# Will this change to a Trainium2 kernel pass its check?

The kernel runs 3 model parts in a row (ast, sdxl, stablelm) on the 8 cores of one Trainium2 chip. It is written with Tile and Bass and kept as a source tree under src/, which a build step joins into one file. The check builds it, runs it in the instruction-level simulator with the race detector on, and compares the outputs with a reference. The source before the change passes.

## The change

~~~diff
--- a/src/ast/attention.py
+++ b/src/ast/attention.py
@@ -1,4 +1,5 @@
 from src.ast.config import CHUNKS, EPS, HEADS, NORM_BANKS, PIECES
+from src.common.consts import zero_row
 from src.common.mlp import Norm, share
 from src.common.qkv import GROUPS, Split, kqv
 from src.common.residual import project, seed
@@ -6,6 +7,7 @@
     cols = p.cols
     g, b = (lambda c, key=key: p.early.get((key, i), c) for key in ("g_a", "b_a"))
     share(k, p, Norm(EPS, g, b, NORM_BANKS, GROUPS), x, filler, buffer=p.hTq)
+    p.ones = zero_row(k, p.Q) if i else 0
     k.warm(1, k.arena.banks[5])
     kqv(k, p, Split(f"ast{i}", HEADS, CHUNKS, bias=lambda b: cols.by_layer("b_kq", i, b), warm=2), after_own)
 def out(k, p, i):
--- a/src/ast/layer.py
+++ b/src/ast/layer.py
@@ -2,7 +2,7 @@
 from src.ast.config import HEADS, LAYERS, WIDTH
 from src.ast.mlp import mlp
 from src.common.attend import attend
-from src.common.consts import clear_qk, ones_row, zero_row
+from src.common.consts import clear_qk, ones_row
 from src.common.dims import HEAD, OWN
 from src.common.norm import measure
 from src.sdxl import memory
@@ -24,11 +24,10 @@
         ones_row(k, p.K, rest)
     for i in range(LAYERS):
         x = p.x_in if i == 0 else p.x
-        p.ones = zero_row(k, p.Q) if i else 0
         if i == 0:
             qkv(k, p, i, x, warm, first_steps)
         else:
-            qkv(k, p, i, x, lambda: (memory.turn(k, sdxl), k.warm(5, k.arena.banks[1])))
+            qkv(k, p, i, x, lambda: (memory.turn(k, sdxl), k.warm(2, k.arena.banks[2])))
         v_bias = lambda u, i=i: p.cols.by_layer("b_v", i, u)[:HEAD]
         attend(k, p, HEADS, window=(22, 27)[i], v_bias=v_bias)
         out(k, p, i)
@@ -38,7 +37,7 @@
             mlp(k, p, i, False, warm, clear_rest, between={12: more_loads})
         else:
             between = {3 * (n + 1): stage for n, stage in enumerate(stages)}
-            mlp(k, p, i, True, lambda: memory.keys_values(k, sdxl), lambda: memory.send(k, sdxl), between)
+            mlp(k, p, i, True, warm, between=between, before=dict(die=lambda: memory.make(k, sdxl)))
 def gather(k, p, y0_all):
     tally, mark = p.x_mark
     tally.wait(k.nc.gpsimd, mark)
--- a/src/ast/mlp.py
+++ b/src/ast/mlp.py
@@ -4,7 +4,7 @@
 from src.common.residual import accumulate, settle
 SDXL_WRAP = 512
 GROUPS = (((0,), None), ((1,), "pair"), ((2, 3), "die"))
-def mlp(k, p, i, last, filler, after_share=None, between={}):
+def mlp(k, p, i, last, filler, after_share=None, between={}, before={}):
     cols = p.cols
     norm = Norm(EPS, lambda c: cols.get(("g_m", i), c), lambda c: cols.get(("b_m", i), c), NORM_BANKS, GROUPS)
     c = Mlp(
@@ -21,7 +21,7 @@
     share(k, p, norm, p.x, filler)
     if after_share:
         after_share()
-    hidden(k, p, c, between)
+    hidden(k, p, c, between, before)
     marks = others(k, p, i, lambda: seeds(k, p, c, PIECES, k.arena.banks[4:6]))
     own(k, p, i, marks, p.y0 if last else p.x, cuts=(SDXL_WRAP,) if last else ())
 def terms(k, p, i, slot, at, cols):
--- a/src/common/arena.py
+++ b/src/common/arena.py
@@ -7,6 +7,7 @@
     cols=(256, 1024),
     wide=(1280, 9216),
     x=(10496, 5120),
+    memT=(15616, 4096),
     b_down=(15616, 2560),
     xn=(20736, 2560),
     hT=(23296, 1920),
@@ -46,7 +47,6 @@
     Vs=(27776, 2560),
     Vc=(35840, 3840),
     mem=(57600, 4096),
-    memT=(62208, 4096),
     q2=(7680, 3840),
     PTc=(39680, 3840),
     mix_tok=(27904, 2560),
--- a/src/common/mlp.py
+++ b/src/common/mlp.py
@@ -36,7 +36,7 @@
     tally, mark = p.x_mark
     tally.wait(k.nc.vector, mark)
     return [seed(k, bank, n, (0, p.x[:, at : at + n], c.wide[1][:, at : at + n])) for (_, _, at, n), bank in zip(pieces, banks)]
-def hidden(k, p, c, between={}):
+def hidden(k, p, c, between={}, before={}):
     nc, banks = k.nc, k.arena.banks
     unit, p.hid_marks = 0, {}
     names = ("gate", "up") if c.gated else ("up",)
@@ -57,6 +57,8 @@
             if n == len(p.h_ready) - 1:
                 together[m, i] = k.pe.tick(ins)
     for slots, got in c.groups:
+        if got in before:
+            before[got]()
         if got:
             tally, mark = p.got[got]
             tally.wait(nc.tensor, mark)
--- a/src/schedule.py
+++ b/src/schedule.py
@@ -37,7 +37,7 @@
         k.norm.start(k)
         memory.constants(k, s)
         def warm():
-            k.warm(10, k.arena.banks[5])
+            k.warm(8, k.arena.banks[2])
         def more_loads():
             s.cols.load(nc.sync)
             q.cols.load(nc.sync)
--- a/src/sdxl/cross_attention.py
+++ b/src/sdxl/cross_attention.py
@@ -7,7 +7,7 @@
 def queries(k, p, between):
     nc, cols = k.nc, p.cols
     g, b = (lambda c: cols.get("g_c", c)), (lambda c: cols.get("b_c", c))
-    ready = layer_norm(k, p.x, EPS, NORM_BANKS, g, b, filler=lambda: k.warm(10, k.arena.banks[5]))
+    ready = layer_norm(k, p.x, EPS, NORM_BANKS, g, b, filler=lambda: k.warm(8, k.arena.banks[5]))
     k.warm(1, k.arena.banks[5])
     for half, bank in enumerate(k.arena.banks[0:2]):
         w = k.stream.use(f"sdxl_cq{half}")
--- a/src/sdxl/layer.py
+++ b/src/sdxl/layer.py
@@ -1,5 +1,4 @@
 from src.common.attend import attend
-from src.common.consts import zero_row
 from src.common.dims import OWN
 from src.sdxl import memory
 from src.sdxl.config import HEADS
@@ -8,7 +7,6 @@
 from src.sdxl.self_attention import out, qkv
 def attention(k, p, y0, x_mark, gather):
     p.x_mark = x_mark
-    p.ones = zero_row(k, p.Q)
     qkv(k, p, y0)
     gather()
     attend(k, p, HEADS, window=39, before=lambda: memory.spread_values(k, p), gelu=False)
--- a/src/sdxl/memory.py
+++ b/src/sdxl/memory.py
@@ -18,7 +18,7 @@
     nc, banks = k.nc, k.arena.banks
     k.loaded("mem", nc.tensor)
     for h in range(2):
-        bank = banks[4 + h]
+        bank = banks[h]
         bank.claim(nc.tensor)
         out = bank.ap.bitcast(BF16)
         for j in range(8):
@@ -29,11 +29,12 @@
         k.act.tick(nc.scalar.copy(dst, out.rearrange("p (c m) -> p c m", c=8)))
         bank.give(k.act)
     p.memT_mark = k.act.at
-def keys_values(k, p):
+def make(k, p):
     keys(k, p)
     values(k, p)
+    send(k, p)
 def keys(k, p):
-    nc, bank = k.nc, k.arena.banks[4]
+    nc, bank = k.nc, k.arena.banks[6]
     w = k.stream.use("sdxl_ck")
     k.act.wait(nc.tensor, p.memT_mark)
     bank.claim(nc.tensor)
@@ -49,7 +50,7 @@
     k.act.tick(nc.scalar.copy(p.k_own[: OWN_KV - P, 1, :], bank.ap[: OWN_KV - P, MEM : 2 * MEM]))
     bank.give(k.act)
 def values(k, p):
-    nc, bank = k.nc, k.arena.banks[5]
+    nc, bank = k.nc, k.arena.banks[7]
     w = k.stream.use("sdxl_cv")
     bank.claim(nc.tensor)
     for c in range(MEM_CHUNKS):
--- a/src/sdxl/mlp.py
+++ b/src/sdxl/mlp.py
@@ -29,7 +29,7 @@
     tally, mark = p.got["past"]
     tally.wait(k.nc.gpsimd, mark)
     k.stream.ahead = 4
-    share(k, p, norm, p.x, lambda: k.warm(10, k.arena.banks[5]))
+    share(k, p, norm, p.x, lambda: k.warm(8, k.arena.banks[5]))
     after_share()
     hidden(k, p, c)
     k.stream.ahead = 5
--- a/src/sdxl/plan.py
+++ b/src/sdxl/plan.py
@@ -35,7 +35,7 @@
         self.maxima = ast.maxima
         self.mixT = a.shared("mixT", [P, 3 * UNIT], BF16, tag="sdxl_mixT")
         self.mem = a.shared("mem", [MEM, MEM_CHUNKS * P], BF16)
-        self.memT = a.shared("memT", [P, MEM_CHUNKS, MEM], BF16)
+        self.memT = a.kept("memT", [P, MEM_CHUNKS, MEM], BF16)
         self.k_own = a.kept("kvc", [P, 2, MEM], BF16, tag="k_own")
         self.v_own = a.put("v_own", [MEM, OWN_KV], BF16, KEPT + KEPT_PLAN["kvc"][0] + 512)
         self.KTc = a.shared("KTc", [P, CHUNKS, MEM], BF16)
--- a/src/sdxl/self_attention.py
+++ b/src/sdxl/self_attention.py
@@ -1,3 +1,4 @@
+from src.common.consts import zero_row
 from src.common.mlp import Norm, share
 from src.common.qkv import GROUPS, Split, kqv
 from src.common.residual import project, seed
@@ -14,7 +15,8 @@
         targets=lambda b: [b, b + 6] if b < 4 else [b],
         again=2,
     )
-    share(k, p, norm, y0, lambda: k.warm(10, k.arena.banks[1]), buffer=p.hTq)
+    share(k, p, norm, y0, lambda: k.warm(9, k.arena.banks[1]), buffer=p.hTq)
+    p.ones = zero_row(k, p.Q)
     k.warm(1, k.arena.banks[5])
     k.stream.window(13, p.got["die_a"])
     kqv(k, p, Split("sdxl", HEADS, CHUNKS))
~~~

## Review

The diff moves memT from the shared plan to offset 15616 of the kept plan, beside b_down with the same offset. This look, taken from the arena.py hunk, asks which tiles lie at bytes 15616 to 19712 of the kept plan, and how kept, shared and put place and order tiles.

~~~text
$ cat -n src/common/arena.py | sed -n '1,80p'
1	from src.common.dims import BANK, BF16, F32, P
2	from src.common.tally import Slot
3	RING = 91 * 1024
4	KEPT = RING
5	KEPT_PLAN = dict(
6	    ident=(0, 256),
7	    cols=(256, 1024),
8	    wide=(1280, 9216),
9	    x=(10496, 5120),
10	    b_down=(15616, 2560),
11	    xn=(20736, 2560),
12	    hT=(23296, 1920),
13	    mix_in=(25216, 1920),
14	    stats=(27136, 192),
15	    small=(27328, 64),
16	    nm2=(27392, 64),
17	    nmb=(27456, 64),
18	    recs=(27520, 64),
19	    onehot=(27584, 1024),
20	    nmc=(28608, 64),
21	    nmcT=(28672, 1152),
22	    kvc=(29824, 832),
23	    lm_tables=(30656, 512),
24	    lm_cos=(31168, 384),
25	    lm_sin=(31840, 384),
26	    lm_masks=(32512, 512),
27	    idle=(33024, 1024),
28	    lm_shift=(34048, 32),
29	    token=(34112, 64),
30	)
31	KEPT_BYTES = 34176
32	SHARED = KEPT + KEPT_BYTES
33	SHARED_PLAN = dict(
34	    Q=(0, 3840),
35	    K=(3840, 7680),
36	    V=(11520, 3968),
37	    PT0=(15488, 4608),
38	    PT1=(20096, 4608),
39	    mixT=(24704, 2304),
40	    mixn0=(27008, 384),
41	    mixn1=(27392, 384),
42	    ast_hT=(49920, 4608),
43	    sdxl_hTq=(54528, 7680),
44	    scratch=(30336, 2304),
45	    KTc=(33280, 2560),
46	    Vs=(27776, 2560),
47	    Vc=(35840, 3840),
48	    mem=(57600, 4096),
49	    memT=(62208, 4096),
50	    q2=(7680, 3840),
51	    PTc=(39680, 3840),
52	    mix_tok=(27904, 2560),
53	    hT_all=(49920, 7680),
54	    sdxl_part=(21760, 7680),
55	    ast_hid=(39680, 4608),
56	    ast_part=(44288, 4608),
57	    ast_sums=(62208, 4608),
58	    sums_in=(39680, 10240),
59	    hid=(57600, 7680),
60	    act0=(65280, 768),
61	    act1=(66048, 768),
62	    lm_hT=(0, 3840),
63	    lm_xres=(3840, 2048),
64	    lm_K=(5888, 3072),
65	    lm_V=(8960, 2112),
66	    lm_K_far=(11520, 3072),
67	    lm_V_far=(14592, 2112),
68	    lm_Q=(16704, 3072),
69	    lm_wv=(29440, 10240),
70	    lm_t0=(39680, 768),
71	    lm_t1=(40448, 768),
72	    lm_spun0=(41216, 768),
73	    lm_spun1=(41984, 768),
74	    lm_PT0=(42752, 1344),
75	    lm_PT1=(44096, 1344),
76	    lm_mixT=(45440, 1536),
77	    lm_y=(46976, 2048),
78	    lm_mix_all=(49920, 6144),
79	    lm_tail=(57600, 2048),
80	    lm_raw_k=(57600, 1536),
~~~

The plan puts memT at 15616 to 19712 (15616 + 4096), over b_down at 15616 to 18176 (15616 + 2560), and below xn at 20736; old shared memT at 62208 overlapped ast_sums. How kept and shared place tiles lies past line 80. This look asks what Arena does when kept and shared are called: does it order overlapping tiles?

~~~text
$ cat -n src/common/arena.py | sed -n '80,150p'
80	    lm_raw_k=(57600, 1536),
81	    lm_raw_q=(59136, 1536),
82	    lm_vT=(60672, 1536),
83	    lm_mix=(62208, 2048),
84	    lm_x_odd=(64256, 2560),
85	)
86	SHARED_BYTES = 66816
87	TOTAL = SHARED + SHARED_BYTES
88	class Arena:
89	    def __init__(self, nc):
90	        self.nc = nc
91	        base = nc.alloc_sbuf_tensor("arena", [P, TOTAL // 4], F32)
92	        self.start = nc.sbuf_base - TOTAL if nc.sbuf_base >= TOTAL else 0
93	        self.base = base
94	        self.placed = []
95	        self.ring = self.put("ring", [P, RING // 2], BF16, 0)
96	        self.psum = nc.alloc_psum_tensor("psum", [P, 8, BANK], F32)
97	        self.banks = [Slot(self.psum[:, i, :]) for i in range(8)]
98	    def put(self, name, shape, dtype, offset):
99	        t = self.nc.alloc_sbuf_tensor_at(name, list(shape), dtype, offset=self.start + offset)
100	        self.placed.append(t)
101	        return t
102	    def kept(self, name, shape, dtype, tag=None):
103	        off, size = KEPT_PLAN[name]
104	        return self._fit(tag or name, shape, dtype, KEPT + off, size)
105	    def shared(self, name, shape, dtype, tag=None):
106	        off, size = SHARED_PLAN[name]
107	        return self._fit(tag or name, shape, dtype, SHARED + off, size)
108	    def _fit(self, name, shape, dtype, offset, size):
109	        need = (2 if dtype == BF16 else 4)
110	        for n in shape[1:]:
111	            need *= n
112	        assert need <= size, (name, shape, need, size)
113	        return self.put(name, shape, dtype, offset)
~~~

The answer is that kept and shared place a tile at a fixed offset through _fit and put (lines 98 to 113). Hazard one is memT written by memory.turn while b_down bytes 15616 to 18176 are live. Who places, loads, reads or writes b_down, memT, k_own and v_own in src/?

~~~text
$ grep -rnE 'b_down|memT|mem_mark|k_own|v_own|p\.mem\b|15616|KEPT_PLAN' src
src/sdxl/layer.py:16:    p.load_wide(k, ("b_co", "b_down"))
src/sdxl/mlp.py:24:        wide=("sdxl_b_down", p.wide_of("b_down")),
src/sdxl/plan.py:1:from src.common.arena import KEPT, KEPT_PLAN, SHARED, SHARED_PLAN
src/sdxl/plan.py:8:WIDE_KEYS = ("b_o", "b_co", "b_down")
src/sdxl/plan.py:32:        self.b_down = a.kept("b_down", [OWN, WIDTH], BF16)
src/sdxl/plan.py:38:        self.memT = a.shared("memT", [P, MEM_CHUNKS, MEM], BF16)
src/sdxl/plan.py:39:        self.k_own = a.kept("kvc", [P, 2, MEM], BF16, tag="k_own")
src/sdxl/plan.py:40:        self.v_own = a.put("v_own", [MEM, OWN_KV], BF16, KEPT + KEPT_PLAN["kvc"][0] + 512)
src/sdxl/plan.py:57:        return self.b_down[:] if key == "b_down" else self.wide[:, WIDE_KEYS.index(key), :]
src/sdxl/plan.py:60:        return Columns(k, "sdxl", KEPT + KEPT_PLAN["cols"][0] + 480, parts, SHARED + SHARED_PLAN["scratch"][0] + 512)
src/sdxl/memory.py:26:            ins = nc.tensor.transpose(out[:, j * P : (j + 1) * P], p.mem[:, c * P : (c + 1) * P], k.ident[:])
src/sdxl/memory.py:28:        dst = p.memT[:, 8 * h : 8 * h + 8, :]
src/sdxl/memory.py:31:    p.memT_mark = k.act.at
src/sdxl/memory.py:38:    k.act.wait(nc.tensor, p.memT_mark)
src/sdxl/memory.py:43:                bank.ap[:rows, col : col + MEM], lhsT=w[:, c, col : col + rows], rhs=p.memT[:, c, :], start=c == 0, stop=c == MEM_CHUNKS - 1
src/sdxl/memory.py:48:    k.act.tick(nc.scalar.copy(p.k_own[:, 0, :], bank.ap[:, :MEM]))
src/sdxl/memory.py:49:    k.act.tick(nc.scalar.copy(p.k_own[: OWN_KV - P, 1, :], bank.ap[: OWN_KV - P, MEM : 2 * MEM]))
src/sdxl/memory.py:56:        ins = nc.tensor.matmul(bank.ap[:, :OWN_KV], lhsT=p.memT[:, c, :], rhs=w[:, c, :], start=c == 0, stop=c == MEM_CHUNKS - 1)
src/sdxl/memory.py:60:    k.act.tick(nc.scalar.copy(p.v_own[:], bank.ap[:, :OWN_KV]))
src/sdxl/memory.py:62:    p.v_own_mark = k.act.at
src/sdxl/memory.py:66:    k.act.wait(k.nc.gpsimd, p.v_own_mark)
src/sdxl/memory.py:79:        out.append((p.k_own[s % P : s % P + n, s // P, :], p.KTc[g % P : g % P + n, g // P, :]))
src/sdxl/memory.py:82:    return [(p.v_own[:], p.Vs[:, OWN_KV * me : OWN_KV * (me + 1)])]
src/common/arena.py:5:KEPT_PLAN = dict(
src/common/arena.py:10:    b_down=(15616, 2560),
src/common/arena.py:49:    memT=(62208, 4096),
src/common/arena.py:103:        off, size = KEPT_PLAN[name]
src/ast/mlp.py:16:        wide=(f"b_down{i}", p.wide_of("b_down", i)),
src/ast/plan.py:3:from src.common.arena import KEPT, KEPT_PLAN, SHARED, SHARED_PLAN
src/ast/plan.py:10:WIDE_KEYS = ("b_o", "b_down")
src/ast/plan.py:14:    return Columns(k, "ast_early", KEPT + KEPT_PLAN["cols"][0], parts, SHARED + SHARED_PLAN["scratch"][0])
src/ast/plan.py:20:    return Columns(k, "ast", KEPT + KEPT_PLAN["cols"][0] + 96, parts, SHARED + SHARED_PLAN["scratch"][0] + 256)
src/ast/plan.py:33:        self.y0 = a.put("ast_y0", [OWN, WIDTH], BF16, KEPT + KEPT_PLAN["x"][0] + 3072)
src/stablelm/plan.py:2:from src.common.arena import KEPT, KEPT_PLAN, SHARED, SHARED_PLAN
src/stablelm/plan.py:59:        return Columns(k, "lm", KEPT + KEPT_PLAN["cols"][0] + 832, parts, SHARED + SHARED_PLAN["scratch"][0] + 768)
~~~

In src/, sdxl/plan.py:32 places b_down and layer.py:16 loads it; memT is written at memory.py:28 and read at 43 and 56; ast_y0 lies at x + 3072 = 13568, its width unread. Hazard two: banks 0 and 1 in turn, 6 and 7 in make. Which waits and counts order memory.py's steps, and what does send block on?

~~~text
$ cat -n src/sdxl/memory.py | sed -n '1,80p'
1	from src.common.dims import BF16, HEAD, P
2	from src.sdxl.config import MEM, MEM_CHUNKS, OWN_KV
3	def constants(k, p):
4	    nc = k.nc
5	    def pool(emit):
6	        k.pool.wait(nc.gpsimd, k.pool.at)
7	        k.pool.tick(emit())
8	    pool(lambda: nc.gpsimd.memset(p.Vc[:, :, HEAD], 1.0))
9	    pool(lambda: nc.gpsimd.memset(p.nmcT[:], 0.0))
10	    pool(lambda: nc.gpsimd.tensor_copy(p.onehot[:], k.ident[:, 0:4].unsqueeze(2).to_broadcast([P, 4, P])))
11	def clear_q2(k, p):
12	    nc = k.nc
13	    k.pe.wait(nc.gpsimd, k.pe.at)
14	    for side, rows in ((0, slice(HEAD, P)), (1, slice(0, HEAD))):
15	        k.pool.wait(nc.gpsimd, k.pool.at)
16	        k.pool.tick(nc.gpsimd.memset(p.q2[rows, :, side, :], 0.0))
17	def turn(k, p):
18	    nc, banks = k.nc, k.arena.banks
19	    k.loaded("mem", nc.tensor)
20	    for h in range(2):
21	        bank = banks[4 + h]
22	        bank.claim(nc.tensor)
23	        out = bank.ap.bitcast(BF16)
24	        for j in range(8):
25	            c = 8 * h + j
26	            ins = nc.tensor.transpose(out[:, j * P : (j + 1) * P], p.mem[:, c * P : (c + 1) * P], k.ident[:])
27	        k.pe.wait(nc.scalar, k.pe.tick(ins))
28	        dst = p.memT[:, 8 * h : 8 * h + 8, :]
29	        k.act.tick(nc.scalar.copy(dst, out.rearrange("p (c m) -> p c m", c=8)))
30	        bank.give(k.act)
31	    p.memT_mark = k.act.at
32	def keys_values(k, p):
33	    keys(k, p)
34	    values(k, p)
35	def keys(k, p):
36	    nc, bank = k.nc, k.arena.banks[4]
37	    w = k.stream.use("sdxl_ck")
38	    k.act.wait(nc.tensor, p.memT_mark)
39	    bank.claim(nc.tensor)
40	    for rows, col in ((P, 0), (OWN_KV - P, P)):
41	        for c in range(MEM_CHUNKS):
42	            ins = nc.tensor.matmul(
43	                bank.ap[:rows, col : col + MEM], lhsT=w[:, c, col : col + rows], rhs=p.memT[:, c, :], start=c == 0, stop=c == MEM_CHUNKS - 1
44	            )
45	    m = k.pe.tick(ins)
46	    k.stream.release("sdxl_ck", m)
47	    k.pe.wait(nc.scalar, m)
48	    k.act.tick(nc.scalar.copy(p.k_own[:, 0, :], bank.ap[:, :MEM]))
49	    k.act.tick(nc.scalar.copy(p.k_own[: OWN_KV - P, 1, :], bank.ap[: OWN_KV - P, MEM : 2 * MEM]))
50	    bank.give(k.act)
51	def values(k, p):
52	    nc, bank = k.nc, k.arena.banks[5]
53	    w = k.stream.use("sdxl_cv")
54	    bank.claim(nc.tensor)
55	    for c in range(MEM_CHUNKS):
56	        ins = nc.tensor.matmul(bank.ap[:, :OWN_KV], lhsT=p.memT[:, c, :], rhs=w[:, c, :], start=c == 0, stop=c == MEM_CHUNKS - 1)
57	    m = k.pe.tick(ins)
58	    k.stream.release("sdxl_cv", m)
59	    k.pe.wait(nc.scalar, m)
60	    k.act.tick(nc.scalar.copy(p.v_own[:], bank.ap[:, :OWN_KV]))
61	    bank.give(k.act)
62	    p.v_own_mark = k.act.at
63	def send(k, p):
64	    tally, mark = p.got["die"]
65	    tally.wait(k.nc.gpsimd, mark)
66	    k.act.wait(k.nc.gpsimd, p.v_own_mark)
67	    k.exchange.send("memory", lambda me, to: key_moves(p, me) + value_moves(p, me))
68	    p.got["memory"] = k.exchange.got("memory")
69	def cuts(start, count, *steps):
70	    edges = {0, count}
71	    for origin, step in steps:
72	        edges |= {e for e in range(1, count) if (start + e - origin) % step == 0}
73	    edges = sorted(edges)
74	    return [(a, b - a) for a, b in zip(edges, edges[1:])]
75	def key_moves(p, me):
76	    out, first = [], OWN_KV * me
77	    for s, n in cuts(first, OWN_KV, (0, P), (first, P)):
78	        g = first + s
79	        out.append((p.k_own[s % P : s % P + n, s // P, :], p.KTc[g % P : g % P + n, g // P, :]))
80	    return out
~~~

Lines 38, 39 and 54 show a wait for memT and bank claims; send waits on got die at line 65 and v_own_mark. The hook in the diff runs make inside hidden. Which PSUM banks does hidden hold when the die hook claims banks 6 and 7, and in which order are its weights used?

~~~text
$ cat -n src/common/mlp.py | sed -n '1,80p'
1	from src.common.dims import ACTF, ALU, OWN, P
2	from src.common.norm import layer_norm
3	from src.common.residual import seed
4	class Norm:
5	    def __init__(self, eps, gain, shift, banks, groups, lands_on=(), **layer_norm):
6	        self.eps, self.gain, self.shift, self.banks = eps, gain, shift, banks
7	        self.groups, self.lands_on, self.layer_norm = groups, lands_on, layer_norm
8	class Mlp:
9	    def __init__(self, layer, chunks, blocks, gated, bias, wide, norm, entry, windows):
10	        self.layer, self.chunks, self.blocks, self.gated = layer, chunks, blocks, gated
11	        self.bias, self.wide, self.groups, self.norm, self.entry, self.windows = bias, wide, norm.groups, norm, entry, windows
12	        self.width = chunks * P
13	def share(k, p, c, x, filler=None, buffer=None):
14	    nc, ex = k.nc, k.exchange
15	    buffer = p.hT_all if buffer is None else buffer
16	    out = buffer[:, 0]
17	    for eng in (nc.vector, nc.scalar):
18	        for _, name in c.groups[1:]:
19	            ex.sent(name).wait(eng, ex.sent(name).at)
20	        if p.h_pair_read:
21	            p.h_pair_read[0].wait(eng, p.h_pair_read[1])
22	    p.h_ready = layer_norm(k, x, c.eps, c.banks, c.gain, c.shift, out=out, filler=filler, **c.layer_norm)
23	    for tally in (k.dve, k.act):
24	        tally.wait(nc.gpsimd, tally.at)
25	    if c.lands_on:
26	        ex.drain(*c.lands_on)
27	    src = out.rearrange("p c n -> p (c n)")
28	    to_slot = lambda me, to: [(src, buffer[:, me ^ to].rearrange("p c n -> p (c n)"))]
29	    names = {s: name for slots, name in c.groups[1:] for s in slots}
30	    for distances in ((1, 2), (3,)):
31	        ex.send(names[distances[-1]], to_slot, distances=distances, ends=lambda d: names[d])
32	    for _, name in c.groups[1:]:
33	        p.got[name] = ex.got(name)
34	def seeds(k, p, c, pieces, banks):
35	    k.loaded(c.wide[0], k.nc.vector)
36	    tally, mark = p.x_mark
37	    tally.wait(k.nc.vector, mark)
38	    return [seed(k, bank, n, (0, p.x[:, at : at + n], c.wide[1][:, at : at + n])) for (_, _, at, n), bank in zip(pieces, banks)]
39	def hidden(k, p, c, between={}):
40	    nc, banks = k.nc, k.arena.banks
41	    unit, p.hid_marks = 0, {}
42	    names = ("gate", "up") if c.gated else ("up",)
43	    k.warm(1, banks[5])
44	    together = {}
45	    first = [(m, i) for m in range(6 // len(names)) for i in range(len(names))]
46	    for n, (j, tally, mark) in enumerate(p.h_ready):
47	        tally.wait(nc.tensor, mark)
48	        for m, i in first:
49	            bank = banks[len(names) * m + i]
50	            entry, block, _ = c.entry(names[i], m)
51	            w = k.stream.use(entry)
52	            if n == 0:
53	                bank.claim(nc.tensor)
54	            ins = nc.tensor.matmul(
55	                bank.ap[:, :OWN], lhsT=w[:, j, block * P : (block + 1) * P], rhs=p.hT_all[:, 0, j, :], start=n == 0, stop=n == len(p.h_ready) - 1
56	            )
57	            if n == len(p.h_ready) - 1:
58	                together[m, i] = k.pe.tick(ins)
59	    for slots, got in c.groups:
60	        if got:
61	            tally, mark = p.got[got]
62	            tally.wait(nc.tensor, mark)
63	        if c.windows.get(got):
64	            k.stream.window(c.windows[got], (tally, mark))
65	        n = len(slots)
66	        cols = slice(slots[0] * OWN, (slots[-1] + 1) * OWN)
67	        for m in range(c.blocks):
68	            if unit in between:
69	                between[unit]()
70	            if unit in c.windows:
71	                k.stream.window(c.windows[unit])
72	            out = p.hid[:, m, cols]
73	            for i, name in enumerate(names):
74	                bank = banks[(len(names) * unit + i) % 6]
75	                entry, block, last = c.entry(name, m)
76	                w = k.stream.use(entry)
77	                if slots == (0,) and (m, i) in together:
78	                    mark = together[m, i]
79	                else:
80	                    bank.claim(nc.tensor)
~~~

Hidden's own banks are 0 to 5 (lines 49 and 74) and the window call at line 64 follows the got wait; the users of banks 6 and 7 remain unread. The windows and the entries' last flags come from ast/mlp.py, in the diff; the between stages are passed on from ast/layer.py. What do they order around group die, and what follows hidden?

~~~text
$ cat -n src/ast/mlp.py | sed -n '1,64p'
1	from src.ast.config import CHUNKS, EPS, NORM_BANKS, OWN_BLOCKS, PIECES
2	from src.common.dims import OWN
3	from src.common.mlp import Mlp, Norm, hid_ready, hidden, seeds, share
4	from src.common.residual import accumulate, settle
5	SDXL_WRAP = 512
6	GROUPS = (((0,), None), ((1,), "pair"), ((2, 3), "die"))
7	def mlp(k, p, i, last, filler, after_share=None, between={}):
8	    cols = p.cols
9	    norm = Norm(EPS, lambda c: cols.get(("g_m", i), c), lambda c: cols.get(("b_m", i), c), NORM_BANKS, GROUPS)
10	    c = Mlp(
11	        f"ast{i}",
12	        CHUNKS,
13	        OWN_BLOCKS,
14	        gated=False,
15	        bias=lambda name, m: cols.get(("b_up", i), m),
16	        wide=(f"b_down{i}", p.wide_of("b_down", i)),
17	        norm=norm,
18	        entry=lambda name, m: (f"ast{i}_up", m, m == OWN_BLOCKS - 1),
19	        windows=dict(die=(16, 14)[i]),
20	    )
21	    share(k, p, norm, p.x, filler)
22	    if after_share:
23	        after_share()
24	    hidden(k, p, c, between)
25	    marks = others(k, p, i, lambda: seeds(k, p, c, PIECES, k.arena.banks[4:6]))
26	    own(k, p, i, marks, p.y0 if last else p.x, cuts=(SDXL_WRAP,) if last else ())
27	def terms(k, p, i, slot, at, cols):
28	    w = k.stream.use(f"ast{i}_down")
29	    for m in range(OWN_BLOCKS):
30	        hid_ready(k, p, m)
31	        yield p.hid[:, m, slot * OWN : (slot + 1) * OWN], w[:, m, at : at + cols]
32	def product(k, p, i, slot, bank, at, cols):
33	    for m, (lhsT, rhs) in enumerate(terms(k, p, i, slot, at, cols)):
34	        ins = k.nc.tensor.matmul(bank.ap[:OWN, :cols], lhsT=lhsT, rhs=rhs, start=m == 0, stop=m == OWN_BLOCKS - 1)
35	    return ins
36	def others(k, p, i, seeds):
37	    nc, ex = k.nc, k.exchange
38	    engines = ((nc.vector, k.dve), (nc.scalar, k.act))
39	    for n, slot in enumerate((3, 2, 1)):
40	        for j, (_, _, at, cols) in enumerate(PIECES):
41	            bank, (eng, tally) = k.arena.banks[(2 * n + j) % 4], engines[j]
42	            sent = ex.sent("sum")
43	            if n == 0:
44	                sent.wait(eng, sent.at)
45	            bank.claim(nc.tensor)
46	            k.pe.wait(eng, k.pe.tick(product(k, p, i, slot, bank, at, cols)))
47	            dst, src = p.part[:, slot - 1, at : at + cols], bank.ap[:OWN, :cols]
48	            tally.tick(nc.vector.tensor_copy(dst, src) if j == 0 else nc.scalar.copy(dst, src))
49	            bank.give(tally)
50	        for tally in (k.dve, k.act):
51	            tally.wait(nc.gpsimd, tally.at)
52	        move = [(p.part[:, slot - 1, :], p.sums_in[:, slot - 1, :])]
53	        ex.send("sum", lambda me, to: move, distances=(slot,), ends=lambda d: f"sum{d}")
54	        if n == 0:
55	            marks = seeds()
56	    return marks
57	def own(k, p, i, seeds, x, cuts):
58	    nc, banks = k.nc, k.arena.banks[4:6]
59	    got = {slot: k.exchange.got(f"sum{slot}") for slot in (3, 2, 1)}
60	    for (_, _, at, cols), bank, mark in zip(PIECES, banks, seeds):
61	        k.dve.wait(nc.tensor, mark)
62	        ins = accumulate(k, bank, cols, terms(k, p, i, 0, at, cols))
63	    k.stream.release(f"ast{i}_down", k.pe.tick(ins))
64	    k.stream.window((0, 8)[i], *got.values())
~~~

The die window for layer 1 is 14 (line 19), and others follows hidden, claiming banks 0 to 3, with gpsimd sends behind make's send, which the change moves from before hidden into it. Hazard three: the stream's entry order, since sdxl_ck and sdxl_cv are now used after ast1_up begins. Where are the stream's order, use, release and window, and banks 6 and 7, set?

~~~text
$ grep -rnE 'sdxl_c[kv]|def (window|release|use|load|loaded|warm|zero_row|sent|drain|entries|send|got|turn|claim|give)\b|stream\.(window|ahead)|_up"|NORM_BANKS =|banks\[6|\[7\]|class Stream|load_wide' src
src/main.py:13:        "ast_w_up": (None, None, DIE),
src/main.py:14:        "ast_b_up": (None, DIE),
src/main.py:21:        "sdxl_w_up": (None, DIE),
src/main.py:23:        "sdxl_b_up": (DIE,),
src/sdxl/self_attention.py:19:    k.stream.window(13, p.got["die_a"])
src/sdxl/self_attention.py:32:    k.stream.ahead = 5
src/sdxl/self_attention.py:33:    k.stream.window(52, p.got["mix_last"])
src/sdxl/config.py:8:NORM_BANKS = ((0, 3, False), (3, 5, True), (5, 8, False), (8, 10, True))
src/sdxl/layer.py:16:    p.load_wide(k, ("b_co", "b_down"))
src/sdxl/mlp.py:31:    k.stream.ahead = 4
src/sdxl/mlp.py:35:    k.stream.ahead = 5
src/sdxl/mlp.py:36:    k.stream.window(17, (k.pe, k.pe.at))
src/sdxl/plan.py:7:COLUMN_KEYS = ("g_a", "b_a", "g_c", "b_c", "g_m", "b_m", "b_gate", "b_up")
src/sdxl/plan.py:66:    def load_wide(self, k, keys):
src/sdxl/memory.py:17:def turn(k, p):
src/sdxl/memory.py:37:    w = k.stream.use("sdxl_ck")
src/sdxl/memory.py:46:    k.stream.release("sdxl_ck", m)
src/sdxl/memory.py:53:    w = k.stream.use("sdxl_cv")
src/sdxl/memory.py:58:    k.stream.release("sdxl_cv", m)
src/sdxl/memory.py:63:def send(k, p):
src/sdxl/cross_attention.py:49:    nc, bank = k.nc, k.arena.banks[7]
src/sdxl/cross_attention.py:98:def turn(k, p, g, mark):
src/sdxl/cross_attention.py:99:    nc, bank = k.nc, k.arena.banks[6]
src/sdxl/cross_attention.py:118:    k.stream.window(52)
src/schedule.py:31:        k.stream.window(9)
src/schedule.py:39:        def warm():
src/schedule.py:45:        stages = [lambda: s.cols.turn(k.arena.banks[6]), *lm_plan.constants(k, q, *k.arena.banks[6:8])]
src/common/core.py:23:    def warm(self, n, bank, cols=512):
src/common/core.py:35:    def loaded(self, name, *engines):
src/common/stream.py:21:class Stream:
src/common/stream.py:34:    def use(self, name, eng=None):
src/common/stream.py:47:    def release(self, name, mark=None):
src/common/stream.py:49:    def window(self, kilobytes, *after):
src/common/mlp.py:64:            k.stream.window(c.windows[got], (tally, mark))
src/common/mlp.py:71:                k.stream.window(c.windows[unit])
src/common/tally.py:21:    def claim(self, eng):
src/common/tally.py:25:    def give(self, tally, mark=None):
src/common/consts.py:25:    def load(self, queue, keys=None):
src/common/consts.py:37:    def turn(self, bank):
src/common/consts.py:64:def zero_row(k, Q):
(67 lines in all)
~~~

The stream lives in src/common/stream.py, with use at line 34 and window at line 49; stages in schedule.py:45 take banks 6 and 7. The list order of sdxl_ck and sdxl_cv was not shown. How does the stream place, load, release and window its entries, and can ast1_up be held behind the two now-late entries?

~~~text
$ cat -n src/common/stream.py | sed -n '1,80p'
1	from src.common.arena import RING
2	from src.common.dims import P
3	from src.common.tally import Tally
4	STEP = 3200
5	AHEAD = 5
6	class Entry:
7	    def __init__(self, name, chunks, *sources):
8	        self.name, self.chunks, self.sources, cols = name, chunks, [], 0
9	        for src in sources:
10	            self.sources.append((cols, src.shape[-1], src))
11	            cols += src.shape[-1]
12	        self.cols = cols
13	        self.bytes = 2 * chunks * cols
14	        self.offset = self.ap = None
15	        self.steps = []
16	        self.marks = []
17	        self.freed = None
18	class Side:
19	    def __init__(self, name, emit, size):
20	        self.name, self.emit, self.bytes = name, emit, size
21	class Stream:
22	    def __init__(self, k):
23	        self.k, self.nc, self.eng = k, k.nc, k.nc.sync
24	        self.sems = [Tally(k.tc, f"load{i}") for i in range(2 * AHEAD)]
25	        self.queue, self.resident, self.by_name, self.late = [], [], {}, []
26	        self.head = 0
27	        self.steps = []
28	        self.ahead = 3
29	    def add(self, items):
30	        self.queue += items
31	        for e in items:
32	            assert e.name not in self.by_name, e.name
33	            self.by_name[e.name] = e
34	    def use(self, name, eng=None):
35	        e = self.by_name[name]
36	        while e.ap is None:
37	            self.late.append(self.queue[0].name)
38	            assert self._next(), f"{name}: the ring is too small for this order"
39	        for tally, mark in e.marks:
40	            tally.wait(eng or self.nc.tensor, mark)
41	        return e.ap
42	    def use_chunk(self, name, c):
43	        e = self.by_name[name]
44	        end, tally, mark = next(s for s in e.steps if s[0] > c)
45	        tally.wait(self.nc.tensor, mark)
46	        return e.ap[:, c, :]
47	    def release(self, name, mark=None):
48	        self.by_name[name].freed = self.k.pe.at if mark is None else mark
49	    def window(self, kilobytes, *after):
50	        left = 1024 * kilobytes
51	        while self.queue and self.queue[0].bytes <= left:
52	            size = self.queue[0].bytes
53	            for tally, mark in after:
54	                tally.wait(self.eng, mark)
55	            if not self._next():
56	                return
57	            left -= size
58	    def _next(self):
59	        e = self.queue[0]
60	        if isinstance(e, Side):
61	            self.queue.pop(0)
62	            e.emit()
63	            return True
64	        at = self.head if self.head + e.bytes <= RING else 0
65	        over = [r for r in self.resident if r.offset < at + e.bytes and r.offset + r.bytes > at]
66	        if any(r.freed is None for r in over):
67	            return False
68	        self.queue.pop(0)
69	        for r in over:
70	            self.k.pe.wait(self.eng, r.freed)
71	        self.resident = [r for r in self.resident if r not in over] + [e]
72	        e.offset = at
73	        flat = self.k.arena.ring[:, at // 2 : at // 2 + e.bytes // 2]
74	        e.ap = flat.rearrange("p (c m) -> p c m", c=e.chunks)
75	        step = max(1, STEP // (2 * e.cols))
76	        for c in range(0, e.chunks, step):
77	            part = slice(c, min(c + step, e.chunks))
78	            self._step([(e.ap[:, part, at : at + n], src[:, part]) for at, n, src in e.sources])
79	            e.steps.append((part.stop, *self.steps[-1]))
80	        e.marks = self.steps[-AHEAD:]
~~~

Lines 34 to 47 and 58 to 80 show that placement is fixed as the kernel is traced: an unfreed overlap stops _next, and a freed one adds a PE wait. The list order is not shown. Which bodies govern the diff's p.ones, warm, claim and give, load_wide's queue, the norm banks and the list entry of sdxl_ck?

~~~text
$ grep -rnE 'p\.ones|\.warm\(|\.claim\(|\.give\(|load_wide\(|_ck|NORM_BANKS = |WIDTH\b.*=|last_dma|zero_row' src/common
src/common/norm.py:57:        bank.claim(nc.tensor)
src/common/norm.py:75:            bank.give(tally)
src/common/norm.py:85:        bank.give(tally)
src/common/core.py:28:        bank.claim(nc.tensor)
src/common/mlp.py:43:    k.warm(1, banks[5])
src/common/mlp.py:53:                bank.claim(nc.tensor)
src/common/mlp.py:80:                    bank.claim(nc.tensor)
src/common/mlp.py:97:                        act.claim(nc.scalar)
src/common/mlp.py:100:                    bank.give(k.act)
src/common/mlp.py:105:                    bank.give(k.dve)
src/common/mlp.py:106:                    act.give(k.dve)
src/common/consts.py:41:        bank.claim(nc.tensor)
src/common/consts.py:46:        bank.give(k.dve)
src/common/consts.py:64:def zero_row(k, Q):
src/common/attend.py:18:    ready = [(k.pool, p.ones), *p.k_marks]
src/common/attend.py:51:                self.k.warm(warm, self.a_bank, 2 * P)
src/common/attend.py:94:        bank.claim(nc.tensor)
src/common/attend.py:99:        bank.give(k.dve)
src/common/attend.py:112:        self.r_bank.claim(nc.tensor)
src/common/attend.py:121:        self.r_bank.give(k.act)
src/common/attend.py:129:            bank.claim(nc.tensor)
src/common/attend.py:133:            pt.claim(nc.scalar)
src/common/attend.py:136:            bank.give(k.act)
src/common/attend.py:150:            bank.claim(nc.tensor)
src/common/attend.py:155:            pt.claim(nc.scalar)
src/common/attend.py:159:            bank.give(k.act)
src/common/attend.py:168:            self.a_bank.claim(nc.tensor)
src/common/attend.py:183:            pt.give(k.pe)
src/common/attend.py:188:        bank.claim(nc.tensor)
src/common/attend.py:196:            pt.give(k.pe)
src/common/attend.py:205:        mixn.claim(nc.vector)
src/common/attend.py:208:        bank.give(k.dve)
src/common/attend.py:213:        self.turn_bank.claim(nc.tensor)
src/common/attend.py:218:        mixn.give(k.pe)
src/common/attend.py:224:        bank.claim(nc.tensor)
src/common/attend.py:232:            mixn.give(k.pe)
src/common/attend.py:245:        bank.give(tally)
src/common/qkv.py:15:            k.warm(s.warm, v_banks[-1])
src/common/qkv.py:58:                bank.claim(T)
src/common/qkv.py:60:    v_bank.claim(T)
(45 lines in all)
~~~

attend.py:18 puts the pool mark p.ones into ready; in src/common no other line uses p.ones, while load_wide's body and the list entry of sdxl_ck were not shown. Hazard one, memT under b_down, turns on sdxl/plan.py, where line 66 defines load_wide. What does that load wait for, on which queue, and which tiles share their bytes?

~~~text
$ cat -n src/sdxl/plan.py | sed -n '22,82p'
22	    out += [Entry(f"sdxl_down{i}", 5, rows(k.ins["sdxl_w_down"], 5 * i, 5)) for i in range(2)]
23	    return out
24	class Plan:
25	    def __init__(self, k, ast):
26	        a = k.arena
27	        self.got = ast.got
28	        self.cols = self.columns(k)
29	        self.x = a.kept("x", [OWN, WIDTH], F32, tag="sdxl_x")
30	        self.y1 = a.kept("x", [OWN, WIDTH], BF16, tag="sdxl_y1")
31	        self.wide = a.kept("wide", [OWN, len(WIDE_KEYS) - 1, WIDTH], BF16, tag="sdxl_wide")
32	        self.b_down = a.kept("b_down", [OWN, WIDTH], BF16)
33	        self.hTq, self.h_pair_read = a.shared("sdxl_hTq", [P, DIE, CHUNKS, OWN], BF16), None
34	        self.Q, self.K, self.V, self.PT, self.mixn, self.mix_in = ast.Q, ast.K, ast.V, ast.PT, ast.mixn, ast.mix_in
35	        self.maxima = ast.maxima
36	        self.mixT = a.shared("mixT", [P, 3 * UNIT], BF16, tag="sdxl_mixT")
37	        self.mem = a.shared("mem", [MEM, MEM_CHUNKS * P], BF16)
38	        self.memT = a.shared("memT", [P, MEM_CHUNKS, MEM], BF16)
39	        self.k_own = a.kept("kvc", [P, 2, MEM], BF16, tag="k_own")
40	        self.v_own = a.put("v_own", [MEM, OWN_KV], BF16, KEPT + KEPT_PLAN["kvc"][0] + 512)
41	        self.KTc = a.shared("KTc", [P, CHUNKS, MEM], BF16)
42	        self.Vs = a.shared("Vs", [MEM, WIDTH], BF16)
43	        self.Vc = a.shared("Vc", [MEM, 2 * CHUNKS, HEAD + 2], BF16)
44	        self.onehot = a.kept("onehot", [P, 4, P], BF16)
45	        self.q2 = a.shared("q2", [P, CHUNKS, 2, OWN], BF16)
46	        self.nmc = a.kept("nmc", [OWN, 2 * CHUNKS], BF16)
47	        self.nmcT = a.kept("nmcT", [P, 3, 2 * OWN], BF16)
48	        self.PTc = a.shared("PTc", [P, 2 * CHUNKS, OWN], BF16)
49	        self.mix_tok = a.shared("mix_tok", [OWN, 2 * CHUNKS, HEAD], BF16)
50	        self.rec = a.kept("stats", [OWN, 2 * CHUNKS], F32, tag="sdxl_rec")
51	        self.hT_all = a.shared("hT_all", [P, 4, CHUNKS, OWN], BF16)
52	        self.acts = [Slot(a.shared(f"act{i}", [P, UNIT], BF16)[:]) for i in range(2)]
53	        self.hid = a.shared("hid", [P, OWN_BLOCKS, 4 * OWN], BF16)
54	        self.part = a.shared("sdxl_part", [P, 3, WIDTH], BF16)
55	        self.sums_in = a.shared("sums_in", [OWN, 4, WIDTH], BF16)
56	    def wide_of(self, key):
57	        return self.b_down[:] if key == "b_down" else self.wide[:, WIDE_KEYS.index(key), :]
58	    def columns(self, k):
59	        parts = [(key, k.ins[f"sdxl_{key}"][:]) for key in COLUMN_KEYS]
60	        return Columns(k, "sdxl", KEPT + KEPT_PLAN["cols"][0] + 480, parts, SHARED + SHARED_PLAN["scratch"][0] + 512)
61	    def memory_items(self, k):
62	        return [
63	            Side("mem", lambda: k.side("mem", self.mem[:], k.ins["sdxl_mem"][:, :]), 4096),
64	            *memory_weights(k),
65	        ]
66	    def load_wide(self, k, keys):
67	        k.dve.wait(k.nc.sync, k.dve.at)
68	        for key in keys:
69	            k.side(f"sdxl_{key}", self.wide_of(key), k.ins[f"sdxl_{key}"][:].partition_broadcast(OWN))
~~~

load_wide makes sync wait on the current DVE mark (line 67); mem, then the memory weights, form one stream list (lines 61 to 65). Where b_down's call falls is not shown. schedule.py:45 puts stages on banks 6 and 7, which make now claims between units. Does any stage, from constants in the StableLM plan, leave one of those banks claimed across units?

~~~text
$ cat -n src/stablelm/plan.py | sed -n '56,125p'
56	        self.anglesT = a.put("lm_anglesT", [32, 2, POSITIONS], BF16, scratch + 192)
57	    def columns(self, k):
58	        parts = [(key, k.ins[f"stablelm_{key}"][:]) for key in COLUMN_KEYS]
59	        return Columns(k, "lm", KEPT + KEPT_PLAN["cols"][0] + 832, parts, SHARED + SHARED_PLAN["scratch"][0] + 768)
60	    def load_angles(self, k, queue):
61	        for i, key in enumerate(("cos", "sin")):
62	            src = k.ins[f"stablelm_{key}"]
63	            k.side("lm_angles", self.angles[:, i, 0:2, :], src[0 : 2 * P, :].rearrange("(c p) f -> p c f", p=P), queue)
64	            k.side("lm_angles", self.angles[: POSITIONS - 2 * P, i, 2, :], src[2 * P :, :], queue)
65	    def load_table(self, k):
66	        table = k.nc.inline_tensor(tables(), name="lm_table")
67	        k.loads["lm_table"] = Tally(k.tc, "load_lm_table")
68	        k.loads["lm_table"].tick(k.nc.gpsimd.dma_start(out=self.tables[:], in_=table[:]), 16)
69	def constants(k, p, bank_a, bank_b):
70	    nc, pool = k.nc, nc_pool(k)
71	    def columns():
72	        p.cols.turn(bank_b)
73	        first = p.cols.first["b_a"]
74	        p.shift_mark = k.dve.tick(nc.vector.tensor_copy(p.shift[:], p.cols.cols[:, first : first + CHUNKS]))
75	        for t, value in ((p.cos, 0.0), (p.sin, 0.0), (p.anglesT, 1.0)):
76	            k.dve.tick(nc.vector.memset(t[:], value))
77	        k.dve.wait(nc.vector, k.dve.at)
78	        pool(lambda: nc.gpsimd.memset(p.masks[:], 0.0))
79	        for i, sign in ((0, 1), (1, -1)):
80	            pool(
81	                lambda: nc.gpsimd.affine_select(
82	                    out=p.masks[:, i], in_=p.masks[:, i], pattern=[[-sign, P]], compare_op=ALU.is_ge, fill=NEVER, base=0, channel_multiplier=sign
83	                )
84	            )
85	    def turn(i):
86	        k.loaded("lm_angles", nc.tensor)
87	        bank_a.claim(nc.tensor)
88	        out = bank_a.ap.bitcast(BF16)
89	        for c in range(3):
90	            n = min(P, POSITIONS - c * P)
91	            ins = nc.tensor.transpose(out[:ROTARY, c * P : c * P + n], p.angles[:n, i, c, :], k.ident[:n, :n])
92	        k.pe.wait(nc.vector, k.pe.tick(ins))
93	        p.turned_mark = k.dve.tick(nc.vector.tensor_copy(p.anglesT[:ROTARY, i, :], out[:ROTARY, :POSITIONS]))
94	        bank_a.give(k.dve)
95	    def spread(i):
96	        k.loaded("lm_table", nc.tensor)
97	        k.dve.wait(nc.tensor, p.turned_mark)
98	        bank_b.claim(nc.tensor)
99	        ins = nc.tensor.matmul(bank_b.ap[:, :POSITIONS], lhsT=p.tables[:32, P:], rhs=p.anglesT[:, i, :], start=True, stop=True)
100	        k.pe.wait(nc.vector, k.pe.tick(ins))
101	        for arm in nc.vector.switch_core_id(n=ARMS):
102	            first = LOCAL * (rank_of(arm) // DIE)
103	            n = min(LOCAL, POSITIONS - first)
104	            nc.vector.tensor_copy((p.cos, p.sin)[i][:, :n], bank_b.ap[:, first : first + n]).then_inc(k.dve.sem, 1)
105	        k.dve.expect(1)
106	        bank_b.give(k.dve)
107	    return [columns, lambda: turn(0), lambda: (spread(0), turn(1)), lambda: spread(1)]
108	def nc_pool(k):
109	    def run(emit):
110	        k.pool.wait(k.nc.gpsimd, k.pool.at)
111	        k.pool.tick(emit())
112	    return run
~~~

No stage leaves a bank claimed: lines 87 and 94, and 98 and 106, pair claim with give in one unit; columns uses turn in consts.py, which claims and gives at lines 41 and 46. Hazard two remains in layer_norm, whose fillers in the diff now use banks 0, 1, 2 and 5. From norm.py:57 outward: can the filler overwrite a bank held by the norm?

~~~text
$ cat -n src/common/norm.py | sed -n '24,90p'
24	    if again:
25	        k.dve.wait(V, k.dve.tick(V.tensor_copy(b.stats[:, n : n + again, :], b.stats[:, :again, :])))
26	    mean, var, rs = b.small[:, 0:1], b.small[:, 1:2], b.small[:, 2:3]
27	    m = k.dve.tick(V.bn_aggr(b.small[:, 0:2], b.stats[:, : n + again, :].rearrange("p a b -> p (a b)")))
28	    k.dve.wait(V, m)
29	    k.dve.wait(nc.gpsimd, k.dve.tick(V.tensor_scalar(rs, var, eps, None, ALU.add)))
30	    k.pool.wait(nc.gpsimd, k.pool.at)
31	    k.pool.wait(V, k.pool.tick(nc.gpsimd.tensor_tensor(rs, rs, b.small[:, 7:8], op=ALU.pow)))
32	    b.measured = 0
33	    return mean, rs
34	def layer_norm(k, x, eps, groups, gain, shift, targets=None, out=None, cols=None, again=0, filler=None):
35	    nc, b = k.nc, k.norm
36	    out = b.hT if out is None else out
37	    cols = cols or slice(0, OWN)
38	    targets = targets or (lambda block: [block])
39	    mean, rs = statistics(k, eps, again)
40	    for tally, mark in b.xn_free:
41	        tally.wait(nc.vector, mark)
42	    blocks = groups[-1][1]
43	    half = (blocks + 1) // 2
44	    marks = []
45	    for a, z in ((0, half), (half, blocks)):
46	        part = slice(a * P, z * P)
47	        for at, tally, mark in b.placed:
48	            if at < z * P:
49	                tally.wait(nc.vector, mark)
50	        marks.append(k.dve.tick(nc.vector.tensor_scalar(b.xn[:, part], x[:, part], mean, rs, ALU.subtract, ALU.mult)))
51	    b.placed = []
52	    if filler:
53	        filler()
54	    turned = []
55	    banks = [k.arena.banks[i] for i in (6, 7, 4, 3)]
56	    for (a, z, _), bank in zip(groups, banks):
57	        bank.claim(nc.tensor)
58	        k.dve.wait(nc.tensor, marks[0 if z <= half else 1])
59	        for c in range(a, z):
60	            dst = bank.ap.bitcast(BF16)[:, (c - a) * OWN : (c - a + 1) * OWN]
61	            t = nc.tensor.transpose(dst, b.xn[:, c * P : (c + 1) * P], k.ident[:OWN, :OWN])
62	        turned.append(k.pe.tick(t))
63	    b.xn_free = [(k.pe, k.pe.at)]
64	    ready = []
65	    for n, ((a, z, on_act), bank, mark) in enumerate(zip(groups, banks, turned)):
66	        eng, tally = (nc.scalar, k.act) if on_act else (nc.vector, k.dve)
67	        k.pe.wait(eng, mark)
68	        for t2, m2 in b.hT_free:
69	            t2.wait(eng, m2)
70	        if gain is None:
71	            src = bank.ap.bitcast(BF16)[:, : (z - a) * OWN].rearrange("p (c n) -> p c n", n=OWN)[:, :, cols]
72	            dst = out[:, a:z, :]
73	            tally.tick(nc.scalar.copy(dst, src) if on_act else nc.vector.tensor_copy(dst, src))
74	            ready += [(n, c, tally, tally.at) for c in range(a, z)]
75	            bank.give(tally)
76	            continue
77	        for c in range(a, z):
78	            src = bank.ap.bitcast(BF16)[:, (c - a) * OWN : (c - a + 1) * OWN][:, cols]
79	            for to in targets(c):
80	                if on_act:
81	                    k.act.tick(nc.scalar.activation(out[:, to, :], src, ACTF.Identity, bias=shift(to), scale=gain(to)))
82	                else:
83	                    k.dve.tick(nc.vector.tensor_scalar(out[:, to, :], src, gain(to), shift(to), ALU.mult, ALU.add))
84	                ready.append((c - a + 2 * (n // 2) + (0.5 if on_act else 0), to, tally, tally.at))
85	        bank.give(tally)
86	    return [r[1:] for r in sorted(ready, key=lambda r: r[0])]
~~~

norm.py runs the filler at lines 52 and 53, before it claims banks 6, 7, 4 and 3 at 55 to 57, so banks 0, 1, 2 and 5 meet no bank the norm holds. Still open are zero_row's own waits, sdxl/layer.py around line 16, and the bodies of warm, claim and give. Does the changed kernel pass the check?

## Verdict

1. The change moves memT onto b_down's bytes, runs keys, values and send before group die, moves zero_row behind share, and changes banks. 2. memT takes 15616 to 15616 + 4096 = 19712, below xn at 20736; kept placement adds no wait (arena.py:98-113). The b_down load waits on the current DVE mark (sdxl/plan.py:67). Called from sdxl/layer.py:16, it likely follows AST's settle, which follows PE's memT reads; that call site was not read. 3. memT's old bytes 62208 to 66304 meet ast_sums at 62208; the move takes the later reads away from them. 4. hidden uses banks 0 to 5 (mlp.py:49, 74). Stages use 6 and 7 but pair claim and give (stablelm/plan.py:87-106), so make's claims likely close. 5. Fillers run before the norm claims 6, 7, 4, 3 (norm.py:52-57); turn on 0 and 1 and warm on 2 do not cut in. 6. make frees sdxl_ck and sdxl_cv before window(14) (mlp.py:64); the extra residency likely spans ast1_up's use, with 91 KB of ring, list order unread. 7. send still waits for got die and v_own_mark, and precedes the sum sends; PE's make waits on no later pool step in the lines read. 8. attend.py:18 still lists p.ones in ready; zero_row's own waits are open, but its later place likely only strengthens them. Weightiest risk: b_down over memT, likely ordered. Likely outcome: passes.

Forecast: passes.

## The check

~~~text
tile_stack_ast_sdxl_stablelm.py: 37 modules, 2497 lines
Relative error of output 0 in the simulator: 3.975e-03
Relative error of output 1 in the simulator: 4.801e-03
Relative error of output 2 in the simulator: 5.088e-03
1 passed
~~~

## What the pass rests on

The check passed, with errors 3.975e-03 to 5.088e-03 in three outputs. memT's old bytes 62208 to 66304 begin where ast_sums does, and make now runs after share's sends, so the new placement is the candidate choice. Which tile is AST's sums_in, on which shared offset, and which lines wait for or read the sums?

~~~text
$ grep -rnE 'sums_in|ast_sums|ast_hid|ast_part|load_wide\(|sum\{' src
src/sdxl/layer.py:14:    p.load_wide(k, ("b_co", "b_down"))
src/sdxl/mlp.py:73:    moves = [(p.part[q : q + n, chunk, :], p.sums_in[row : row + n, slot, :]) for row, n, chunk, q in runs]
src/sdxl/mlp.py:88:            ins = accumulate(k, bank, cols, [(k.ident[:OWN, :OWN], p.sums_in[:, slot, part] if slot else p.part[:OWN, 0, part])])
src/sdxl/plan.py:55:        self.sums_in = a.shared("sums_in", [OWN, 4, WIDTH], BF16)
src/sdxl/plan.py:66:    def load_wide(self, k, keys):
src/common/arena.py:55:    ast_hid=(39680, 4608),
src/common/arena.py:56:    ast_part=(44288, 4608),
src/common/arena.py:57:    ast_sums=(62208, 4608),
src/common/arena.py:58:    sums_in=(39680, 10240),
src/ast/layer.py:35:            sdxl.load_wide(k, ("b_o",))
src/ast/mlp.py:52:        move = [(p.part[:, slot - 1, :], p.sums_in[:, slot - 1, :])]
src/ast/mlp.py:53:        ex.send("sum", lambda me, to: move, distances=(slot,), ends=lambda d: f"sum{d}")
src/ast/mlp.py:59:    got = {slot: k.exchange.got(f"sum{slot}") for slot in (3, 2, 1)}
src/ast/mlp.py:69:            ins = accumulate(k, bank, cols, [(k.ident[:OWN, :OWN], p.sums_in[:, slot - 1, at : at + cols])])
src/ast/plan.py:45:        self.hid = a.shared("ast_hid", [P, OWN_BLOCKS, DIE * OWN], BF16)
src/ast/plan.py:47:        self.part = a.shared("ast_part", [OWN, DIE - 1, WIDTH], BF16)
src/ast/plan.py:48:        self.sums_in = a.shared("ast_sums", [OWN, DIE - 1, WIDTH], BF16)
src/ast/plan.py:53:    def load_wide(self, k, i, keys=WIDE_KEYS):
src/ast/plan.py:60:        wide = [Side(f"ast_wide{i}{key}", lambda i=i, key=key: self.load_wide(k, i, (key,)), 1536) for i in range(LAYERS) for key in WIDE_KEYS]
~~~

AST's sums_in is ast_sums at 62208 (ast/plan.py:48), its slots sent at ast/mlp.py:52 and 53 and read at 69; load_wide for b_down falls at sdxl/layer.py:14 now. The open point is whether a peer's send waits for the receiver. Where is the exchange defined, and where does it acquire or wait?

~~~text
$ grep -rnE 'class Exchange|acquire|wait_inc|block_collective|def drain|def sent|def got|remote' src/common
src/common/exchange.py:6:class Exchange:
src/common/exchange.py:15:    def sent(self, name):
src/common/exchange.py:48:                self.nc.gpsimd.remote_dma_fused(transfers, local_sem=self.sent(name).sem)
src/common/exchange.py:58:    def got(self, name):
src/common/exchange.py:60:    def drain(self, *names):
~~~

The exchange is src/common/exchange.py, which issues remote_dma_fused at line 48 on gpsimd; no acquire was shown in src/common. This look asks whether send makes the sender wait for anything at the receiver, which would order a peer's sum write after this core's reads of memT, and how the arrivals are counted.

~~~text
$ cat -n src/common/exchange.py | sed -n '1,66p'
1	from concourse import bass
2	from src.common.chip import ARMS, ENGINES, FAR, NEAR, place_of, rank_of
3	from src.common.dims import CORES, DIE
4	from src.common.tally import Tally
5	PORTS = 32
6	class Exchange:
7	    def __init__(self, k):
8	        self.k, self.nc = k, k.nc
9	        self.arrivals, self.departures = {}, {}
10	        self.due = {}
11	    def arrived(self, name):
12	        if name not in self.arrivals:
13	            self.arrivals[name] = Tally(self.k.tc, f"arrived_{name}")
14	        return self.arrivals[name]
15	    def sent(self, name):
16	        if name not in self.departures:
17	            self.departures[name] = Tally(self.k.tc, f"sent_{name}")
18	        return self.departures[name]
19	    def send(self, name, plan, distances=range(CORES), ends=None):
20	        ends = ends or (lambda d: name)
21	        near, far = [d for d in distances if d < DIE], [d for d in distances if d >= DIE]
22	        if far:
23	            groups = ((NEAR, near), (FAR, far))
24	        elif len(near) > 1 and near[0] < 2:
25	            groups = ((NEAR, near[0::2]), (FAR, near[1::2]))
26	        else:
27	            groups = ((NEAR | FAR, near),)
28	        width = ENGINES * (3 - len(groups))
29	        for d in distances:
30	            self.arrived(ends(d))
31	            self.due[ends(d)] = self.due.get(ends(d), 0) + width
32	        counts, idle = set(), []
33	        for arm in self.nc.gpsimd.switch_core_id(n=ARMS):
34	            me = rank_of(arm)
35	            transfers = []
36	            for mask, group in groups:
37	                pieces = []
38	                for d in group:
39	                    moves = plan(me, me ^ d)
40	                    end = dict(write_sem=self.arrived(ends(d)).sem, **place_of(arm, me ^ d))
41	                    moves = [m for src, dst in moves for m in cut(src, dst)]
42	                    if mask == FAR:
43	                        moves = moves[len(moves) // 2 :] + moves[: len(moves) // 2]
44	                    pieces += [([src], [bass.Dst(dst, **end)]) for src, dst in moves]
45	                if pieces:
46	                    transfers.append(bass.RemoteDMATransfer(dma_engine_mask=mask, pieces=pieces))
47	            if transfers:
48	                self.nc.gpsimd.remote_dma_fused(transfers, local_sem=self.sent(name).sem)
49	                counts.add(width * len(transfers))
50	            else:
51	                idle.append(rank_of(arm))
52	        assert len(counts) == 1, (name, counts)
53	        if idle:
54	            for arm in self.nc.gpsimd.switch_core_id(n=ARMS):
55	                if rank_of(arm) in idle:
56	                    self.nc.gpsimd.sem_inc(self.sent(name).sem, max(counts))
57	        self.sent(name).expect(counts.pop())
58	    def got(self, name):
59	        return self.arrived(name), self.arrived(name).expect(self.due.pop(name))
60	    def drain(self, *names):
61	        for name, tally in self.departures.items():
62	            if not names or name in names:
63	                tally.wait(self.nc.gpsimd, tally.at)
64	def cut(src, dst):
65	    side = dst if "SB" in str(dst.space) else src
66	    first, n = side.start_partition(), side.shape[0]
~~~

The answer is that send issues remote_dma_fused at line 48 with no wait for a receiver in lines 19 to 57; arrivals are counted for the reader. The sum writes to ast_sums are thus held back by peers' own data needs. Does memT, put back on bytes 62208 to 66304, fail now that make follows share?

The safety rests on memT's new place, outside ast_sums. make reads memT in PE matmuls after share has sent this core's hidden input, which is what a peer's pair or die work awaits from this core. A peer may then compute its part and send a sum into ast_sums without any wait for these reads (exchange.py:19-57, ast/mlp.py:52-53). With memT back at 62208, its bytes meet ast_sums, and a remote sum write meets PE's memT reads with nothing ordering them.

~~~diff
--- a/src/sdxl/plan.py
+++ b/src/sdxl/plan.py
@@ -35,7 +35,7 @@
         self.maxima = ast.maxima
         self.mixT = a.shared("mixT", [P, 3 * UNIT], BF16, tag="sdxl_mixT")
         self.mem = a.shared("mem", [MEM, MEM_CHUNKS * P], BF16)
-        self.memT = a.kept("memT", [P, MEM_CHUNKS, MEM], BF16)
+        self.memT = a.put("memT", [P, MEM_CHUNKS, MEM], BF16, SHARED + SHARED_PLAN["ast_sums"][0])
         self.k_own = a.kept("kvc", [P, 2, MEM], BF16, tag="k_own")
         self.v_own = a.put("v_own", [MEM, OWN_KV], BF16, KEPT + KEPT_PLAN["kvc"][0] + 512)
         self.KTc = a.shared("KTc", [P, CHUNKS, MEM], BF16)
~~~

Data race: the build succeeds, and the race detector raises RaceCondition between a peer's remote DMA write into ast_sums and this core's PE matmul reads of memT in keys or values.

~~~text
tile_stack_ast_sdxl_stablelm.py: 37 modules, 2497 lines
E   concourse.bass_interp.WorkerRaceCondition: Worker process crashed during simulation: 4 (exit code 1), 6 (exit code 1), 8 (exit code 1)
E   Worker 4 raised bass_rust.RaceCondition: Multi-core race on timed_kernel/ast_sums_121: prior op issued by core 3, current op issued by core 2 (detected on core 3)
E   WRITE(timed_kernel/ast_sums_121) without proper synchronization with prior op READ(timed_kernel/memT_135) which is core 3 PE instruction #814, but this WRITE is only synchronized with core 3 PE instructions through #703.
E   Prior Instruction I-7926 :  PE Matmult out=[dt.float32@psum_set+3584:[[4096, 128], [1, 160]]] in=[dt.bfloat16@timed_kernel/ring_94_set+23296:[[46592, 128], [1, 160]], dt.bfloat16@timed_kernel/memT_135_set:[[2048, 128], [1, 128]]] start_tensor_calc=True stop_tensor_calc=False tile_size=(128, 128) tile_position=(0, 0)  layer=timed_kernel
E   Current Instruction I-9402 :  PL RemoteDMAHostgenTriggerAnt out=[dt.bfloat16@timed_kernel/ast_sums_121_set:[[2304, 32], [1, 768]], dt.bfloat16@timed_kernel/ast_sums_121_set+73728:[[2304, 32], [1, 768]], dt.bfloat16@timed_kernel/ast_sums_121_set+147456:[[2304, 32], [1, 768]]] in=[dt.bfloat16@timed_kernel/ast_part_120_set:[[2304, 32], [1, 768]], dt.bfloat16@timed_kernel/ast_part_120_set+73728:[[2304, 32], [1, 768]], dt.bfloat16@timed_kernel/ast_part_120_set+147456:[[2304, 32], [1, 768]]] local_sem_update=SyncUpdate(sync_type='semaphore', id=144, ant_name='sent_sum', update_mode='sem-add-imm', update_value=16, update_reg=None) dma_engine_masks=[65535, 65535, 65535] alu_ops=[0, 0, 0] n_srcs=[1, 1, 1] n_dsts=[1, 1, 1] dst_core_ids=[7, 7, 7] dst_routing_ids=[0, 0, 0] dst_write_sems=[659, 659, 147] dst_write_sem_names=['', '', 'arrived_sum1'] src_core_ids=[256, 256, 256] src_read_sems=[256, 256, 256] src_read_sem_names=['', '', '']  layer=timed_kernel
E   Prior READ AP: PhysicalAccessPattern(ap=[[2048, 128], [1, 128]], offset=0, dtype=dt.bfloat16, dynamic_ap_info=None, memref='timed_kernel/memT_135', memsetref='timed_kernel/memT_135_set', shape_register=None, bass_ap=None)
E   Current WRITE AP: PhysicalAccessPattern(ap=[[2304, 32], [1, 768]], offset=147456, dtype=dt.bfloat16, dynamic_ap_info=None, memref='timed_kernel/ast_sums_121', memsetref='timed_kernel/ast_sums_121_set', shape_register=None, bass_ap=None)
E   Shadow view of prior READ:875
E   Shadow view of current WRITE:674
E   Prior Instruction Traceback:
E     File "test_sim_stack_ast_sdxl_stablelm.py", line 1161, in test_tile_stack_ast_sdxl_stablelm
E       _rtest()
E     File "test_sim_stack_ast_sdxl_stablelm.py", line 867, in test_tile_stack_ast_sdxl_stablelm
E       _ret = tile_stack_ast_sdxl_stablelm_kernel(tc, ins, outs)
E     File "src/main.py:35, in tile_stack_ast_sdxl_stablelm_kernel
E       schedule__run(tc, ins, outs)
E     File "src/schedule.py:46, in schedule__run
E       ast_layer__run(k, a, warm, more_loads, stages, s)
E     File "src/ast/layer.py:40, in ast_layer__run
E       ast_mlp__mlp(k, p, i, True, warm, between=between, before=dict(die=lambda: sdxl_memory__make(k, sdxl)))
E     File "src/ast/mlp.py:24, in ast_mlp__mlp
E       common_mlp__hidden(k, p, c, between, before)
E     File "src/common/mlp.py:61, in common_mlp__hidden
E       before[got]()
E     File "src/ast/layer.py:40, in <lambda>
E       ast_mlp__mlp(k, p, i, True, warm, between=between, before=dict(die=lambda: sdxl_memory__make(k, sdxl)))
E     File "src/sdxl/memory.py:34, in sdxl_memory__make
E       sdxl_memory__values(k, p)
E     File "src/sdxl/memory.py:57, in sdxl_memory__values
E       ins = nc.tensor.matmul(bank.ap[:, :sdxl_config__OWN_KV], lhsT=p.memT[:, c, :], rhs=w[:, c, :], start=c == 0, stop=c == sdxl_config__MEM_CHUNKS - 1)
E   Current Instruction Traceback:
E     File "test_sim_stack_ast_sdxl_stablelm.py", line 1161, in test_tile_stack_ast_sdxl_stablelm
E       _rtest()
E     File "test_sim_stack_ast_sdxl_stablelm.py", line 867, in test_tile_stack_ast_sdxl_stablelm
E       _ret = tile_stack_ast_sdxl_stablelm_kernel(tc, ins, outs)
E     File "src/main.py:35, in tile_stack_ast_sdxl_stablelm_kernel
E       schedule__run(tc, ins, outs)
E     File "src/schedule.py:46, in schedule__run
E       ast_layer__run(k, a, warm, more_loads, stages, s)
E     File "src/ast/layer.py:40, in ast_layer__run
...
E       self.nc.gpsimd.remote_dma_fused(transfers, local_sem=self.sent(name).sem)
E     File "concourse/bass.py", line 778, in checked
E   (The other workers' errors are in this exception's `raised`, and on stderr.)
1 failed
~~~

## Why

memory.make now reads memT inside hidden, after share's sends, and the change moves memT from shared offset 62208, where ast_sums begins, to kept offset 15616. In the source keys_values was share's filler, so gpsimd's wait on k.act (common/mlp.py:23-24) put share's sends behind these reads; Exchange.send itself holds no wait on the receiver. With memT put back over ast_sums, worker 4 raised RaceCondition: core 2's write to ast_sums (arrived_sum1) was synchronized with core 3's PE only through instruction #703, the memT read being #814. That run isolates the placement; the runs do not isolate the b_down overlap, the bank choices or zero_row. memT over ast_sums held in the source, with its reads emitted before share's sends, and failed with them after; off ast_sums, the later reads held.

Read before the verdict: src/common/arena.py:1-80, src/common/arena.py:80-150, src/sdxl/memory.py:1-80, src/common/mlp.py:1-80, src/ast/mlp.py:1-64, src/common/stream.py:1-80, src/sdxl/plan.py:22-82, src/stablelm/plan.py:56-125, src/common/norm.py:24-90.
